# Will this change to a Trainium2 kernel pass its check?

The kernel runs 3 model parts in a row (ditxl, bertb, codegen350) on the 8 cores of one Trainium2 chip. It is written with Tile and Bass and kept as a source tree under src/, which a build step joins into one file. The check builds it, runs it in the instruction-level simulator with the race detector on, and compares the outputs with a reference. The source before the change passes.

## The change

~~~diff
--- a/src/common/sems.py
+++ b/src/common/sems.py
@@ -4,7 +4,7 @@
     "own1 sent2 own2 at_pe at_max at_row at_exp at_pv at_mix"
 ).split()
 DITXL = (
-    "w_q w_v b1_pe b1_dve rows_m rows_1 rows_d co_pe co_dve md_pe md_act md_dve md_h md_ha x_m1 x_m2 sd_st sd_ag "
+    "w_q w_v b1_pe b1_dve rows_m rows_1 rows_d co_pe co_dve md_pe md_act md_dve md_h x_m1 x_m2 sd_st sd_ag "
     "sd_act ln_nm ln_ev ln_tp qk_pe qk_act qk_dve qv_pe qv_act qt_pe qt_act qt_dve own_pe own_dve x_mix0 x_mix1 "
     "op0_pe op0_dve op0_act op1_pe op1_dve op1_act x_h2_00 x_h2_01 x_h2_02 x_h2_10 x_h2_11 x_h2_12 up_pe up_act dn_pe dn_dve x_ff_00 x_ff_01 "
     "x_ff_02 x_ff_10 x_ff_11 x_ff_12 rd_pe rd_dve ro_pe ro_act x_y0_0 x_y0_1"
--- a/src/ditxl/columns.py
+++ b/src/ditxl/columns.py
@@ -6,7 +6,7 @@
     k.pe.wait_ge(s.rows_1, 16)
     ps = k.bank(bank, dt=BF)[:, : c.M1]
     k.pe.transpose(ps, t.d_rows1[:], t.ident[: c.M1, : c.M1]).then_inc(s.b1_pe, 1)
-    k.dve.wait_ge(s.b1_pe, 1)
+    k.dve.wait_ge(s.b1_pe, 2)
     k.dve.tensor_scalar(t.d_b1[:, 9:18], ps[:, 9:18], 1.0, None, ALU.add)
     k.dve.tensor_copy(t.d_b1[:, 0:9], ps[:, 0:9]).then_inc(s.b1_dve, 1)
 def columns(k, bank):
@@ -20,6 +20,6 @@
     t, s = k.t, k.s
     k.dve.wait_ge(s.co_dve, 1)
     k.dve.tensor_copy(t.d_bm[:], t.d_cols[:, 0:36]).then_inc(s.co_dve, 1)
-    k.dve.wait_ge(s.co_dve, 2)
+    k.dve.wait_ge(s.co_dve, 4)
     k.dve.tensor_scalar(t.d_bm[:, 18:27], t.d_cols[:, 18:27], 1.0, None, ALU.add).then_inc(s.co_dve, 1)
 
--- a/src/ditxl/heads.py
+++ b/src/ditxl/heads.py
@@ -9,8 +9,8 @@
     a, s, pe = heads(k), k.s, k.pe
     tile = lambda i: (attn.s_tile(k, a, 0, i), attn.maximum(k, a, 0, i))
     bank = a.o_banks[1]
-    qkv.tokens(k)
     columns.columns(k, 4)
+    qkv.biases(k, 5)
     qkv.turn(k, 0)
     qkv.empty_turn(k, k.act, 0, 0), qkv.empty_turn(k, k.dve, 1, 0)
     qkv.turn(k, 1)
@@ -31,5 +31,5 @@
     attn.second_half(
         k, a, {("T0", 0): lambda: mod.second_sums(k, bank), ("T0", 1): lambda: mod.second_rest(k, bank),
                ("T0", 3): lambda: (columns.second_biases(k), mod.second_rows(k, bank)), ("row1",): lambda: pe.wait_ge(s.md_dve, 9),
-               **{("T1", 2 + i): lambda i=i: mod.second_sum(k, a.o_banks[0], i) for i in range(4)}})
+               })
 
--- a/src/ditxl/ln1.py
+++ b/src/ditxl/ln1.py
@@ -1,7 +1,5 @@
 from src.common.kernel import ALU
-from src.common.warm import warm
 from src.ditxl import config as c
-from src.ditxl.stats import moments, rstd
 def scale(k, j):
     t, s, dve = k.t, k.s, k.dve
     dve.wait_ge(s.sd_act, 2 * (j // 2) + 2)
@@ -23,23 +21,4 @@
     out = t.d_xT[:, :, 128 * j : 128 * j + 128]
     act.wait_ge(s.ln_tp, j + 1)
     act.copy(out, slot).then_inc(s.ln_ev, 1)
-def ln1(k, first, total):
-    moments(k, 0), moments(k, 1)
-    rstd(k, 0)
-    first()
-    moments(k, 2), moments(k, 3)
-    rstd(k, 1)
-    scale(k, 0), scale(k, 1)
-    moments(k, 4), moments(k, 5)
-    for j in range(c.NT):
-        turn(k, j)
-        warm(k, 6, 2)
-        if j >= 2:
-            scale(k, j)
-        empty(k, j)
-        if j == 1:
-            rstd(k, 2)
-        if j == 3:
-            total()
-    warm(k, 6, 6)
 
--- a/src/ditxl/mod.py
+++ b/src/ditxl/mod.py
@@ -34,50 +34,50 @@
     last.then_inc(s.md_pe, 1)
     dve.wait_ge(s.md_pe, pe_at + 1)
     dve.tensor_copy(mine[:], ps[:, :n]).then_inc(s.md_dve, 1)
+def selector(k, bank):
+    t, s, f = k.t, k.s, c.KC
+    k.dve.wait_ge(s.su_pool, IDENT + 1)
+    one = t.ident_f[:f, :f]
+    k.dve.tensor_copy(t.d_sel9[:], one.unsqueeze(1).to_broadcast([f, 8, f])).then_inc(s.b1_dve, 1)
+    k.pe.wait_ge(s.b1_dve, 1)
+    k.pe.matmul(k.bank(bank)[: 8 * f, :f], t.d_sel9[:].rearrange("f r g -> f (r g)"), one, start=True, stop=True).then_inc(s.b1_pe, 1)
+    k.dve.wait_ge(s.b1_pe, 1)
+    k.dve.tensor_copy(t.d_sel[:], k.bank(bank)[: 8 * f, :f]).then_inc(s.b1_dve, 1)
 def rows(k, ps, n, mine, out, pe_at, dve_at):
     t, s, pe, dve = k.t, k.s, k.pe, k.dve
     pe.wait_ge(s.md_dve, dve_at + 1)
-    pe.wait_ge(s.su_pool, IDENT + 1)
-    pe.matmul(ps[:n, :128], mine[:], t.ident_f[:], start=True, stop=True).then_inc(s.md_pe, 1)
+    for a in range(n // c.KC):
+        last = pe.matmul(ps[: c.KC, 128 * a : 128 * a + 128], mine[:, c.KC * a : c.KC * a + c.KC], t.ident_f[:], start=True, stop=True)
+    last.then_inc(s.md_pe, 1)
     dve.wait_ge(s.md_pe, pe_at + 2)
-    dve.tensor_copy(out[:], ps[:n, :128]).then_inc(s.md_dve, 1)
+    dve.tensor_copy(out[:].rearrange("f a n -> f (a n)"), ps[: c.KC, : 128 * (n // c.KC)]).then_inc(s.md_dve, 1)
     k.pool.wait_ge(s.md_dve, dve_at + 2)
-def total(k, bank, n, every, sem, dve_at, senders=range(8)):
+def total(k, bank, n, every, sem, dve_at):
     t, s, pe = k.t, k.s, k.pe
-    if senders[0] == 0:
-        pe.wait_ge(sem, exchange.RECV)
-        pe.wait_ge(s.md_dve, dve_at + 2)
-    for r in senders:
-        last = pe.matmul(k.bank(bank)[:, :n], every[:, r, :], t.ident_f[:n, :n], start=r == 0, stop=r == 7)
-    if senders[-1] == 7:
-        last.then_inc(s.md_pe, 1)
-def first(k, bank):
+    pe.wait_ge(sem, exchange.RECV)
+    pe.wait_ge(s.md_dve, dve_at + 2)
+    pe.wait_ge(s.b1_dve, 2)
+    for a in range(n // c.KC):
+        last = pe.matmul(k.bank(bank)[:, c.KC * a : c.KC * a + c.KC], every[:, a, :], t.d_sel[:], start=True, stop=True)
+    last.then_inc(s.md_pe, 1)
+STACK = "R b a f -> S (R b) a f"
+def first_sums(k, bank):
     t, ps = k.t, k.bank(bank)
     sums(k, ps, t.d_wm1, range(c.M1), "d_wm1")
     rest(k, ps, t.d_wm1b, c.M1, "d_wm1b", t.d_m1, 1)
-    rows(k, ps, c.M1, t.d_m1, t.d_m1r, 1, 3)
-    exchange.gather(k, t.d_m1a[:], t.d_m1r[:], k.s.x_m1, "R b f -> S b R f", k.s.sent_m1)
+def first_rows(k, bank):
+    t = k.t
+    rows(k, k.bank(bank), c.M1, t.d_m1, t.d_m1r, 1, 3)
+    exchange.gather(k, t.d_m1a[:], t.d_m1r[:], k.s.x_m1, STACK, k.s.sent_m1)
 def first_total(k, bank):
     total(k, bank, c.M1, k.t.d_m1a, k.s.x_m1, 3)
 def first_columns(k, bank):
     t, s, dve = k.t, k.s, k.dve
     ps = k.bank(bank)
     dve.wait_ge(s.md_pe, 4)
-    dve.wait_ge(s.b1_dve, 1)
+    dve.wait_ge(s.b1_dve, 3)
+    dve.tensor_add(t.d_sc1[:], ps[:, 9:18], t.d_b1[:, 9:18]).then_inc(s.md_dve, 1)
     dve.tensor_add(t.d_sh1[:], ps[:, 0:9], t.d_b1[:, 0:9]).then_inc(s.md_dve, 1)
-    dve.tensor_add(t.d_sc1[:], ps[:, 9:18], t.d_b1[:, 9:18]).then_inc(s.md_dve, 1)
-def apply_first(k):
-    t, s, dve, act = k.t, k.s, k.dve, k.act
-    dve.wait_ge(s.md_dve, 7)
-    dve.wait_ge(s.ln_ev, c.NT)
-    act.wait_ge(s.md_dve, 7)
-    act.wait_ge(s.ln_ev, c.NT)
-    for j in range(c.KC):
-        sc, sh = t.d_sc1[:, j : j + 1], t.d_sh1[:, j : j + 1]
-        if j % 3 == 2:
-            act.activation(t.d_hT[:, j, :], t.d_xT[:, j, :], ACT.Identity, bias=sh, scale=sc).then_inc(s.md_ha, 1)
-        else:
-            dve.tensor_scalar(t.d_hT[:, j, :], t.d_xT[:, j, :], sc, sh, ALU.mult, ALU.add).then_inc(s.md_h, 1)
 def second_sums(k, bank):
     sums(k, k.bank(bank), k.t.d_wm2, range(c.M2), "d_wm2")
 def second_rest(k, bank):
@@ -85,16 +85,14 @@
 def second_rows(k, bank):
     t = k.t
     rows(k, k.bank(bank), c.M2, t.d_m2, t.d_m2r, 4, 7)
-    exchange.gather(k, t.d_m2a[:], t.d_m2r[:], k.s.x_m2, "R b f -> S b R f", k.s.sent_m2)
-def second_sum(k, bank, i):
-    if i == 0:
-        k.pe.wait_ge(k.s.at_mix, 2)
-    total(k, bank, c.M2, k.t.d_m2a, k.s.x_m2, 7, range(2 * i, 2 * i + 2))
+    exchange.gather(k, t.d_m2a[:], t.d_m2r[:], k.s.x_m2, STACK, k.s.sent_m2)
+def second_total(k, bank):
+    total(k, bank, c.M2, k.t.d_m2a, k.s.x_m2, 7)
 def second_values(k, bank):
     t, s, dve = k.t, k.s, k.dve
     b = t.d_cols
     dve.wait_ge(s.md_pe, 7)
-    dve.wait_ge(s.co_dve, 3)
+    dve.wait_ge(s.co_dve, 5)
     dve.tensor_add(t.d_mod[:].rearrange("p m f -> p (m f)"), k.bank(bank)[:, : c.M2], t.d_bm[:]).then_inc(s.md_dve, 1)
     dve.wait_ge(s.md_dve, 10)
     dve.tensor_mul(t.d_mbo[:], t.d_mod[:, 0, :], b[:, c.B_O : c.B_O + 9]).then_inc(s.md_dve, 1)
--- a/src/ditxl/plan.py
+++ b/src/ditxl/plan.py
@@ -9,9 +9,9 @@
         ("d_rows", [ROWS, 128], BF, "load", "ln1"), ("d_cols", [128, ROWS], F32, "ln1", "cattn"), ("d_bm", [128, M2], F32, "ln1", "attn"),
         ("d_rows1", [M1, 128], BF, "load", "ln1"), ("d_b1", [128, M1], F32, "ln1", "ln1"), ("d_cond", [2, 128], BF, "load", "ln1"), ("d_cc", [128, 2], F32, "ln1", "ln1"),
         ("d_th", [128, 2], F32, "ln1", "ln1"), ("d_half", [128, 2], F32, "ln1", "ln1"), ("d_silu", [128, 2], BF, "ln1", "attn"),
-        ("d_m1", [128, M1], F32, "ln1", "ln1"), ("d_m1r", [M1, 128], F32, "ln1", "ln1"),
-        ("d_sh1", col, F32, "ln1", "qkv"), ("d_sc1", col, F32, "ln1", "qkv"),
-        ("d_m2", [128, M2], F32, "qkv", "attn"), ("d_m2r", [M2, 128], F32, "qkv", "attn"),
+        ("d_m1", [128, M1], F32, "ln1", "ln1"), ("d_m1r", [KC, 2, 128], F32, "ln1", "ln1"), ("d_sel9", [KC, 8, KC], F32, "load", "load"), ("d_sel", [8 * KC, KC], F32, "load", "attn"),
+        ("d_sh1", col, BF, "ln1", "qkv"), ("d_sc1", col, F32, "ln1", "qkv"),
+        ("d_m2", [128, M2], F32, "qkv", "attn"), ("d_m2r", [KC, 4, 128], F32, "qkv", "attn"), ("d_bqk", [128, 4], F32, "qkv", "qkv"), ("d_bv", [1, 144], BF, "qkv", "qkv"),
         ("d_mod", [128, 4, KC], F32, "attn", "cattn"), ("d_mbo", col, F32, "attn", "oproj"), ("d_mbd", col, F32, "attn", "cattn"),
         ("d_st", [128, NT, 3, 6], F32, "ln1", "ln1"), ("d_mv", [128, NT, 2], F32, "ln1", "ln1"), ("d_rs", [128, NT], F32, "ln1", "ln1"),
         ("d_nmax", [128, 2 * NT], BF, "attn", "attn"), ("d_rec", [128, NT, 1], F32, "attn", "attn"),
@@ -20,10 +20,10 @@
     x, at = run(at, ("d_x", [128, NT, D], BF, "load", "ln1"), ("d_xh", [128, 3, D], BF, "ln1", "ln1"))
     p, _ = run(x[0][3], ("d_pT", [128, 2, NT, T], BF, "attn", "attn"))
     qk, _ = run(x[0][3], ("d_qk", [128, NT, 288], BF, "qkv", "qkv"))
-    xt, at = run(at, ("d_xT", [128, KC, T], BF, "ln1", "ln1"), ("d_wm1", [128, 128 * M1], BF, "load", "ln1"), ("d_wm1b", [16, 128 * M1], BF, "load", "ln1"))
+    xt, at = run(at, ("d_xT", [128, KC, T], BF, "ln1", "qkv"), ("d_wm1", [128, 128 * M1], BF, "load", "ln1"), ("d_wm1b", [16, 128 * M1], BF, "load", "ln1"))
     rest, at = run(
         at,
-        ("d_hT", [128, KC, T], BF, "ln1", "qkv"), ("d_wqkv", [128, 3, KC, 144], BF, "load", "qkv"),
+        ("d_ws", [128, 3, KC, 144], BF, "ln1", "qkv"), ("d_wqkv", [128, 3, KC, 144], BF, "load", "qkv"),
         *((f"d_{n}T{h}", [128, T], BF, "load", "attn") for n in "qk" for h in range(2)), ("d_vA", [128, NT, 2, E + 1], BF, "load", "attn"),
     )
     return x + p + qk + xt + rest, at
@@ -39,7 +39,7 @@
         ("d_xb", ch, F32, "attn", f), ("d_mT", ch, BF, f, f), ("d_rb", ch, BF, f, f), ("d_c", ch, BF, f, f),
         ("d_sq", ch, BF, f, f), ("d_rstd", [128, 2, L], F32, f, f), ("d_t", ch, BF, f, f),
     )
-    blocks, _ = run(mid, ("d_m1a", [M1, 8, 128], F32, "load", "ln1"), ("d_m2a", [M2, 8, 128], F32, "load", "attn"))
+    blocks, _ = run(mid, ("d_m1a", [8 * KC, 2, 128], F32, "load", "ln1"), ("d_m2a", [8 * KC, 4, 128], F32, "load", "attn"))
     last, end = run(
         mid,
         ("d_h2", ch, BF, f, "upn"), ("d_out", [L, 2, D], BF, "upn", "cattn"), ("d_r", ch, F32, f, "cattn"), ("d_y", ch, BF, "dnc", "cattn"),
--- a/src/ditxl/qkv.py
+++ b/src/ditxl/qkv.py
@@ -1,7 +1,7 @@
 from src.common.kernel import ACT, ALU
 from src.common.stream import landed
 from src.ditxl import config as c
-TILE_BANK = (6, 7, 0, 1, 2, 3)
+TILE_BANK = (6, 7)
 V_BANK = (4, 5)
 TURN_BANK = ((6, 0), (2, 6))
 def fixed(k):
@@ -13,30 +13,60 @@
         pool.wait_ge(s.su_fix, i)
         pool.memset(out, value).then_inc(s.su_fix, 1)
 FIXED = 8
-def tokens(k):
+def weights(k):
+    t, s, dve = k.t, k.s, k.dve
+    dve.wait_ge(s.md_dve, 6)
+    dve.wait_ge(s.w_q, 16)
+    landed(k, dve, "d_wk")
+    for j in range(c.KC):
+        dve.tensor_scalar(t.d_ws[:, 0:2, j, :], t.d_wqkv[:, 0:2, j, :], t.d_sc1[:, j : j + 1], None, ALU.mult).then_inc(s.md_h, 1)
+def weights_v(k):
+    t, s, dve = k.t, k.s, k.dve
+    dve.wait_ge(s.w_v, 16)
+    for j in range(c.KC):
+        dve.tensor_scalar(t.d_ws[:, 2, j, :], t.d_wqkv[:, 2, j, :], t.d_sc1[:, j : j + 1], None, ALU.mult).then_inc(s.md_h, 1)
+def tokens(k, n):
     t, s, pe = k.t, k.s, k.pe
-    pe.wait_ge(s.w_q, 16)
-    landed(k, pe, "d_wk")
+    engine, done = ((k.act, s.qk_act), (k.dve, s.qk_dve))[n % 2]
+    pe.wait_ge(s.ln_ev, n + 1)
+    if n >= 2:
+        pe.wait_ge(done, n // 2)
+    ps = k.bank(TILE_BANK[n % 2])[:, :288]
     for j in range(c.KC):
-        pe.wait_ge((s.md_h, s.md_h, s.md_ha)[j % 3], (2 * (j // 3) + 1, 2 * (j // 3) + 2, j // 3 + 1)[j % 3])
-        for n in range(c.NT):
-            last = pe.matmul(k.bank(TILE_BANK[n])[:, :288], t.d_hT[:, j, 128 * n : 128 * n + 128], t.d_wqkv[:, 0:2, j, :], start=j == 0, stop=j == c.KC - 1)
-            if j == c.KC - 1:
-                last.then_inc(s.qk_pe, 1)
-    for n in range(c.NT):
-        engine, done = ((k.act, s.qk_act), (k.dve, s.qk_dve))[n % 2]
-        engine.wait_ge(s.qk_pe, n + 1)
-        src = k.bank(TILE_BANK[n])[:, :288]
-        (engine.copy(t.d_qk[:, n, :], src) if engine is k.act else engine.tensor_copy(t.d_qk[:, n, :], src)).then_inc(done, 1)
+        if n == 0:
+            pe.wait_ge(s.md_h, j + 1)
+        last = pe.matmul(ps, t.d_xT[:, j, 128 * n : 128 * n + 128], t.d_ws[:, 0:2, j, :], start=j == 0, stop=j == c.KC - 1)
+    last.then_inc(s.qk_pe, 1)
+    engine.wait_ge(s.qk_pe, n + 1)
+    (engine.copy(t.d_qk[:, n, :], ps) if engine is k.act else engine.tensor_copy(t.d_qk[:, n, :], ps)).then_inc(done, 1)
+def biases(k, bank):
+    t, s, pe, dve = k.t, k.s, k.pe, k.dve
+    ps = k.bank(bank)
+    pe.wait_ge(s.md_dve, 7)
+    pe.wait_ge(s.w_v, 16)
+    for i in range(2):
+        for h in range(2):
+            for j in range(c.KC):
+                at = 2 * i + h
+                pe.matmul(ps[: c.E, at : at + 1], t.d_wqkv[:, i, j, c.E * h : c.E * h + c.E], t.d_sh1[:, j : j + 1], start=j == 0, stop=j == c.KC - 1)
+    for j in range(c.KC):
+        last = pe.matmul(ps[0:1, 8:152], t.d_sh1[:, j : j + 1], t.d_wqkv[:, 2, j, :], start=j == 0, stop=j == c.KC - 1)
+    last.then_inc(s.co_pe, 1)
+    dve.wait_ge(s.co_dve, 1)
+    dve.wait_ge(s.co_pe, 2)
+    dve.tensor_add(t.d_bqk[: c.E, :], ps[: c.E, 0:4], t.d_cols[: c.E, c.B_Q : c.B_Q + 4]).then_inc(s.co_dve, 1)
+    dve.tensor_copy(t.d_bv[:], ps[0:1, 8:152]).then_inc(s.co_dve, 1)
 def v(k, u):
     t, s, pe, act = k.t, k.s, k.pe, k.act
     if u == 0:
-        pe.wait_ge(s.w_v, 16)
+        pe.wait_ge(s.md_h, 2 * c.KC)
+        pe.wait_ge(s.co_dve, 3)
     ps = k.bank(V_BANK[u])
+    pe.matmul(ps[:, :432].rearrange("p (i n) -> p i n", i=3), t.ones[0:1, :], t.d_bv[:].unsqueeze(1).to_broadcast([1, 3, 144]), start=True, stop=False, skip_group_check=True)
     for i in range(3):
         for j in range(c.KC):
             n = 128 * (3 * u + i)
-            last = pe.matmul(ps[:, 144 * i : 144 * i + 144], t.d_hT[:, j, n : n + 128], t.d_wqkv[:, 2, j, :], start=j == 0, stop=j == c.KC - 1)
+            last = pe.matmul(ps[:, 144 * i : 144 * i + 144], t.d_xT[:, j, n : n + 128], t.d_ws[:, 2, j, :], start=False, stop=j == c.KC - 1, skip_group_check=True)
     last.then_inc(s.qv_pe, 1)
     act.wait_ge(s.qv_pe, u + 1)
     act.copy(t.d_vA[:, 3 * u : 3 * u + 3, :, : c.E], ps[:, :432].rearrange("p (i h e) -> p i h e", i=3, h=2)).then_inc(s.qv_act, 1)
@@ -55,9 +85,9 @@
 def empty_turn(k, engine, i, h):
     t, s = k.t, k.s
     out = ((t.d_qT0, t.d_qT1), (t.d_kT0, t.d_kT1))[i][h][: c.E, :]
-    at = (c.B_Q, c.B_K)[i] + h
-    ps, bias = k.bank(TURN_BANK[h][i], 2)[: c.E, : c.T], t.d_cols[: c.E, at : at + 1]
-    engine.wait_ge(s.co_dve, 1)
+    at = 2 * i + h
+    ps, bias = k.bank(TURN_BANK[h][i], 2)[: c.E, : c.T], t.d_bqk[: c.E, at : at + 1]
+    engine.wait_ge(s.co_dve, 2)
     engine.wait_ge(s.su_fix, FIXED)
     engine.wait_ge(s.qt_pe, 2 * h + i + 1)
     if engine is k.act:
--- a/src/plan.py
+++ b/src/plan.py
@@ -15,8 +15,7 @@
 EARLY, MIDDLE_AT = d.early(EARLY_AT)
 D_FF, b_ff_at = d.ff(EARLY_AT)
 B_FF, c_wup_at = b.ff(b_ff_at)
-C_WUP, k0_at = c.wup(c_wup_at)
-K0, k0_end = c.key(k0_at, 0, "oproj")
+C_WUP, early_end = c.wup(c_wup_at)
 V3, _ = c.values(EARLY_AT, "bqkv", 3)
 C_RECEIVED, received_end = c.received(EARLY_AT + 9216)
 MIDDLE, ROWS_AT = d.middle(MIDDLE_AT)
@@ -36,11 +35,12 @@
 C_WDN, at = c.wdn(at)
 C_ACTS, c_acts_end = c.acts(at)
 K2, k3_at = c.key(k2_at, 2, "load")
-K3, end = c.key(k3_at, 3, "load")
+K3, k0_at = c.key(k3_at, 3, "load")
+K0, end = c.key(k0_at, 0, "load")
 PLAN = CONST + D_COLS + B_COLS + C_CONSTS + EARLY + D_FF + B_FF + C_WDN + C_WUP + V3 + C_RECEIVED + MIDDLE + V12 + B_ROWS + B_OVER_UP + V0
 PLAN += ROWS + B_ACTS + C_WO + B_FIRST + D_MOD2 + C_WQKV + C_ACTS + K0 + K1 + K2 + K3
 FREE = END - BASE - end
-assert received_end <= EARLY_AT + 2 * 6912 and k0_end <= MIDDLE_AT and over_wo_end <= ff_at and over_up_end <= ff_at + 10368
+assert received_end <= EARLY_AT + 2 * 6912 and early_end <= MIDDLE_AT and over_wo_end <= ff_at and over_up_end <= ff_at + 10368
 assert c_acts_end <= k2_at and acts_end <= FIRST_AT, (c_acts_end - k2_at, acts_end - FIRST_AT)
 assert FREE >= 0, FREE
 LOADED = {"late_f": {"c_wdn", "c_wo"}, "late_v": {"c_v0", "c_v1", "c_v2", "c_v3"}}
--- a/src/schedule.py
+++ b/src/schedule.py
@@ -13,29 +13,47 @@
 from src.plan import FIRST, LOADED, SECOND, SUM
 from src.common import exchange, setup
 from src.common.warm import warm
-from src.ditxl import columns, down, heads, ln1, load, mod, oproj, out, own, qkv, up
+from src.ditxl import columns, down, heads, ln1, load, mod, oproj, out, own, qkv, stats, up
 BF, ACT = mybir.dt.bfloat16, mybir.ActivationFunctionType
-def first_vectors(k):
-    mod.silu(k)
-    load.short_rows(k)
-    columns.first_biases(k, 6)
-    mod.first(k, 7)
-    load.late_rows(k), load.rows(k), bload.rows(k), gload.rows(k)
 def start(k):
     k.act.preload_act_table_set("exp_and_others")
     setup.constants(k)
     load.early(k)
     qkv.fixed(k)
-    mod.cond(k, 7)
+    mod.cond(k, 7), mod.selector(k, 5)
     k.act.preload_act_table_set("natural_log_exp_and_others")
-    ln1.ln1(k, lambda: first_vectors(k), lambda: mod.first_total(k, 7))
-    mod.first_columns(k, 7)
-    mod.apply_first(k)
+    mod.silu(k)
+    stats.moments(k, 0), stats.moments(k, 1), stats.rstd(k, 0)
+    load.short_rows(k)
+    columns.first_biases(k, 6)
+    stats.moments(k, 2)
+    mod.first_sums(k, 7)
+    ln1.scale(k, 0), ln1.scale(k, 1)
+    mod.first_rows(k, 7)
+    load.late_rows(k), load.rows(k), bload.rows(k), gload.rows(k)
+    for j in range(2):
+        ln1.turn(k, j), ln1.empty(k, j)
+    stats.moments(k, 3), stats.rstd(k, 1)
+    stats.moments(k, 4)
+    ln1.scale(k, 2), ln1.scale(k, 3)
+    ln1.turn(k, 2), ln1.empty(k, 2)
+    stats.moments(k, 5), stats.rstd(k, 2)
+    ln1.turn(k, 3), ln1.empty(k, 3)
+    mod.first_total(k, 7), mod.first_columns(k, 7)
+    qkv.weights(k)
+    ln1.scale(k, 4), ln1.scale(k, 5)
+    qkv.tokens(k, 0)
+    ln1.turn(k, 4), ln1.empty(k, 4)
+    qkv.tokens(k, 1)
+    ln1.turn(k, 5), ln1.empty(k, 5)
+    for n in range(2, 6):
+        qkv.tokens(k, n)
+    qkv.weights_v(k)
 def ditxl(k):
     heads.run(k)
     oproj.send_mix(k)
     own.own_rows(k, 6)
-    mod.second_values(k, 4)
+    mod.second_total(k, 4), mod.second_values(k, 4)
     own.residual(k, 6)
     oproj.turn(k, 0), oproj.project(k, 0)
     bqkv.columns(k, 7)
~~~

## Review

No result has been printed so far; the diff alone shows that the change rewrites the modulation exchange, the LN1 order, the QKV projection and the placement of K0. What do the old modulation functions in src/ditxl/mod.py wait on and increment, and in which order?

~~~text
$ cat -n src/ditxl/mod.py | sed -n '1,80p'
1	from src.common import exchange
2	from src.common.kernel import ACT, ALU, BF
3	from src.common.setup import IDENT
4	from src.common.stream import landed
5	from src.ditxl import config as c
6	def cond(k, bank):
7	    t, s = k.t, k.s
8	    k.pe.wait_ge(s.su_pool, IDENT)
9	    k.pe.wait_ge(s.rows_m, 32)
10	    ps = k.bank(bank, dt=BF)[:, :2]
11	    k.pe.transpose(ps, t.d_cond[:], t.ident[:2, :2]).then_inc(s.md_pe, 1)
12	    k.dve.wait_ge(s.md_pe, 1)
13	    k.dve.tensor_copy(t.d_cc[:], ps).then_inc(s.md_dve, 1)
14	    k.act.wait_ge(s.md_dve, 1)
15	    k.act.activation(t.d_th[:], t.d_cc[:], ACT.Tanh, scale=0.5).then_inc(s.md_act, 1)
16	    k.dve.wait_ge(s.md_dve, 1)
17	    k.dve.tensor_scalar(t.d_half[:], t.d_cc[:], 0.5, None, ALU.mult).then_inc(s.md_dve, 1)
18	def silu(k):
19	    t, s = k.t, k.s
20	    k.dve.wait_ge(s.md_dve, 2)
21	    k.dve.wait_ge(s.md_act, 1)
22	    k.dve.scalar_tensor_tensor(t.d_silu[:], t.d_th[:], 1.0, t.d_half[:], ALU.add, ALU.mult).then_inc(s.md_dve, 1)
23	def sums(k, ps, w, blocks, load):
24	    t, s, pe = k.t, k.s, k.pe
25	    landed(k, pe, load)
26	    pe.wait_ge(s.md_dve, 3)
27	    for b in blocks:
28	        pe.matmul(ps[:, b : b + 1], w[:, 128 * b : 128 * b + 128], t.d_silu[:, 0:1], start=b == 0, stop=False, skip_group_check=True)
29	def rest(k, ps, w, n, load, mine, pe_at):
30	    t, s, pe, dve = k.t, k.s, k.pe, k.dve
31	    landed(k, pe, load)
32	    for b in range(n):
33	        last = pe.matmul(ps[:, b : b + 1], w[:, 128 * b : 128 * b + 128], t.d_silu[:16, 1:2], start=False, stop=True, skip_group_check=True)
34	    last.then_inc(s.md_pe, 1)
35	    dve.wait_ge(s.md_pe, pe_at + 1)
36	    dve.tensor_copy(mine[:], ps[:, :n]).then_inc(s.md_dve, 1)
37	def rows(k, ps, n, mine, out, pe_at, dve_at):
38	    t, s, pe, dve = k.t, k.s, k.pe, k.dve
39	    pe.wait_ge(s.md_dve, dve_at + 1)
40	    pe.wait_ge(s.su_pool, IDENT + 1)
41	    pe.matmul(ps[:n, :128], mine[:], t.ident_f[:], start=True, stop=True).then_inc(s.md_pe, 1)
42	    dve.wait_ge(s.md_pe, pe_at + 2)
43	    dve.tensor_copy(out[:], ps[:n, :128]).then_inc(s.md_dve, 1)
44	    k.pool.wait_ge(s.md_dve, dve_at + 2)
45	def total(k, bank, n, every, sem, dve_at, senders=range(8)):
46	    t, s, pe = k.t, k.s, k.pe
47	    if senders[0] == 0:
48	        pe.wait_ge(sem, exchange.RECV)
49	        pe.wait_ge(s.md_dve, dve_at + 2)
50	    for r in senders:
51	        last = pe.matmul(k.bank(bank)[:, :n], every[:, r, :], t.ident_f[:n, :n], start=r == 0, stop=r == 7)
52	    if senders[-1] == 7:
53	        last.then_inc(s.md_pe, 1)
54	def first(k, bank):
55	    t, ps = k.t, k.bank(bank)
56	    sums(k, ps, t.d_wm1, range(c.M1), "d_wm1")
57	    rest(k, ps, t.d_wm1b, c.M1, "d_wm1b", t.d_m1, 1)
58	    rows(k, ps, c.M1, t.d_m1, t.d_m1r, 1, 3)
59	    exchange.gather(k, t.d_m1a[:], t.d_m1r[:], k.s.x_m1, "R b f -> S b R f", k.s.sent_m1)
60	def first_total(k, bank):
61	    total(k, bank, c.M1, k.t.d_m1a, k.s.x_m1, 3)
62	def first_columns(k, bank):
63	    t, s, dve = k.t, k.s, k.dve
64	    ps = k.bank(bank)
65	    dve.wait_ge(s.md_pe, 4)
66	    dve.wait_ge(s.b1_dve, 1)
67	    dve.tensor_add(t.d_sh1[:], ps[:, 0:9], t.d_b1[:, 0:9]).then_inc(s.md_dve, 1)
68	    dve.tensor_add(t.d_sc1[:], ps[:, 9:18], t.d_b1[:, 9:18]).then_inc(s.md_dve, 1)
69	def apply_first(k):
70	    t, s, dve, act = k.t, k.s, k.dve, k.act
71	    dve.wait_ge(s.md_dve, 7)
72	    dve.wait_ge(s.ln_ev, c.NT)
73	    act.wait_ge(s.md_dve, 7)
74	    act.wait_ge(s.ln_ev, c.NT)
75	    for j in range(c.KC):
76	        sc, sh = t.d_sc1[:, j : j + 1], t.d_sh1[:, j : j + 1]
77	        if j % 3 == 2:
78	            act.activation(t.d_hT[:, j, :], t.d_xT[:, j, :], ACT.Identity, bias=sh, scale=sc).then_inc(s.md_ha, 1)
79	        else:
80	            dve.tensor_scalar(t.d_hT[:, j, :], t.d_xT[:, j, :], sc, sh, ALU.mult, ALU.add).then_inc(s.md_h, 1)
~~~

src/ditxl/mod.py lines 6 to 80 gave the md_pe and md_dve counts of cond to apply_first. Hazards so far: counts of md_dve, co_dve and b1_dve, xT lifetime, bank sharing. Where do the DITXL tiles lie and for which phases?

~~~text
$ cat -n src/ditxl/plan.py | sed -n '1,54p'
1	from concourse import mybir
2	from src.common.arena import run
3	from src.ditxl.config import D, E, KC, L, M1, M2, NT, ROWS, T
4	BF, F32 = mybir.dt.bfloat16, mybir.dt.float32
5	def columns(at):
6	    col = [128, KC]
7	    return run(
8	        at,
9	        ("d_rows", [ROWS, 128], BF, "load", "ln1"), ("d_cols", [128, ROWS], F32, "ln1", "cattn"), ("d_bm", [128, M2], F32, "ln1", "attn"),
10	        ("d_rows1", [M1, 128], BF, "load", "ln1"), ("d_b1", [128, M1], F32, "ln1", "ln1"), ("d_cond", [2, 128], BF, "load", "ln1"), ("d_cc", [128, 2], F32, "ln1", "ln1"),
11	        ("d_th", [128, 2], F32, "ln1", "ln1"), ("d_half", [128, 2], F32, "ln1", "ln1"), ("d_silu", [128, 2], BF, "ln1", "attn"),
12	        ("d_m1", [128, M1], F32, "ln1", "ln1"), ("d_m1r", [M1, 128], F32, "ln1", "ln1"),
13	        ("d_sh1", col, F32, "ln1", "qkv"), ("d_sc1", col, F32, "ln1", "qkv"),
14	        ("d_m2", [128, M2], F32, "qkv", "attn"), ("d_m2r", [M2, 128], F32, "qkv", "attn"),
15	        ("d_mod", [128, 4, KC], F32, "attn", "cattn"), ("d_mbo", col, F32, "attn", "oproj"), ("d_mbd", col, F32, "attn", "cattn"),
16	        ("d_st", [128, NT, 3, 6], F32, "ln1", "ln1"), ("d_mv", [128, NT, 2], F32, "ln1", "ln1"), ("d_rs", [128, NT], F32, "ln1", "ln1"),
17	        ("d_nmax", [128, 2 * NT], BF, "attn", "attn"), ("d_rec", [128, NT, 1], F32, "attn", "attn"),
18	    )
19	def early(at):
20	    x, at = run(at, ("d_x", [128, NT, D], BF, "load", "ln1"), ("d_xh", [128, 3, D], BF, "ln1", "ln1"))
21	    p, _ = run(x[0][3], ("d_pT", [128, 2, NT, T], BF, "attn", "attn"))
22	    qk, _ = run(x[0][3], ("d_qk", [128, NT, 288], BF, "qkv", "qkv"))
23	    xt, at = run(at, ("d_xT", [128, KC, T], BF, "ln1", "ln1"), ("d_wm1", [128, 128 * M1], BF, "load", "ln1"), ("d_wm1b", [16, 128 * M1], BF, "load", "ln1"))
24	    rest, at = run(
25	        at,
26	        ("d_hT", [128, KC, T], BF, "ln1", "qkv"), ("d_wqkv", [128, 3, KC, 144], BF, "load", "qkv"),
27	        *((f"d_{n}T{h}", [128, T], BF, "load", "attn") for n in "qk" for h in range(2)), ("d_vA", [128, NT, 2, E + 1], BF, "load", "attn"),
28	    )
29	    return x + p + qk + xt + rest, at
30	def second_mod(at):
31	    return run(at, ("d_wm2", [128, 128 * M2], BF, "load", "attn"), ("d_wm2b", [16, 128 * M2], BF, "load", "attn"))
32	def middle(at):
33	    return run(at, ("d_wo", [128, KC, D], BF, "load", "oproj"), ("d_wup", [128, KC, 576], BF, "load", "boproj"), ("d_wdn", [128, 5, D], BF, "load", "cqkv"))
34	def rows(at):
35	    ch, f = [128, 2, KC, L], "oproj"
36	    first, mid = run(
37	        at,
38	        ("d_mix", [128, NT, 144], BF, "attn", "attn"), ("d_mr", [L, 2, 8, 144], BF, "load", f), ("d_xo", [2 * L, D], BF, "load", f),
39	        ("d_xb", ch, F32, "attn", f), ("d_mT", ch, BF, f, f), ("d_rb", ch, BF, f, f), ("d_c", ch, BF, f, f),
40	        ("d_sq", ch, BF, f, f), ("d_rstd", [128, 2, L], F32, f, f), ("d_t", ch, BF, f, f),
41	    )
42	    blocks, _ = run(mid, ("d_m1a", [M1, 8, 128], F32, "load", "ln1"), ("d_m2a", [M2, 8, 128], F32, "load", "attn"))
43	    last, end = run(
44	        mid,
45	        ("d_h2", ch, BF, f, "upn"), ("d_out", [L, 2, D], BF, "upn", "cattn"), ("d_r", ch, F32, f, "cattn"), ("d_y", ch, BF, "dnc", "cattn"),
46	    )
47	    return first + blocks + last, end
48	def ff(at):
49	    every = [128, 8, KC, L]
50	    return run(
51	        at,
52	        ("d_h2a0", every, BF, "oproj", "upn"), ("d_pr0", every, BF, "oproj", "upn"), ("d_h2a1", every, BF, "oproj", "boproj"),
53	        ("d_hid", [128, 5, 384], BF, "upc", "cqkv"), ("d_part", every, BF, "dnc", "cattn"), ("d_pr1", every, BF, "oproj", "cattn"),
54	    )
~~~

src/ditxl/plan.py lines 20 to 22 start d_pT and d_qk at x[0][3], likely the start of d_x, so d_qk may share bytes with d_x while LN1 still runs. How does src/common/arena.py compute the fourth field of each entry?

~~~text
$ grep -rnE . src/common/arena.py
1:from types import SimpleNamespace
2:from concourse import mybir
3:BASE, END = 16512, 229344
4:BANK = 512
5:BANKS = 8
6:PHASES = ["load", "ln1", "qkv", "attn", "oproj", "upc", "dnc", "upn", "bqkv", "battn", "dnn", "nout", "boproj", "bup", "bdn", "bout", "cqkv", "cattn", "cout"]
7:SIZE = {mybir.dt.bfloat16: 2, mybir.dt.float32: 4}
8:def nbytes(shape, dtype):
9:    n = SIZE[dtype]
10:    for d in shape[1:]:
11:        n *= d
12:    return -(-n // 32) * 32
13:def run(at, *entries):
14:    plan = []
15:    for name, shape, dtype, first, last in entries:
16:        plan.append((name, shape, dtype, at, first, last))
17:        at += nbytes(shape, dtype)
18:    return plan, at
19:def check(plan):
20:    rows = [(n, o, o + nbytes(s, d), PHASES.index(a), PHASES.index(z)) for n, s, d, o, a, z in plan]
21:    for i, (n, o, e, a, z) in enumerate(rows):
22:        assert BASE + e <= END and a <= z, (n, e)
23:        for m, p, f, b, y in rows[:i]:
24:            assert e <= p or f <= o or z < b or y < a, f"{n} and {m} share bytes in one phase"
25:def place_all(nc, plan):
26:    check(plan)
27:    return SimpleNamespace(**{n: nc.alloc_sbuf_tensor_at(n, list(s), d, offset=BASE + o) for n, s, d, o, _, _ in plan})
~~~

src/common/arena.py lines 13 to 27 show static addresses and a build check by phase names, so d_qk lies on d_x from its first byte, and that build check does not order the engines. How does the gather in src/common/exchange.py pass the new pattern?

~~~text
$ cat -n src/common/exchange.py | sed -n '1,44p'
1	from concourse.replica_groups import CoreAddress, get_dma_mask_from_physical, logical_to_physical_core_id
2	RECV = 16
3	SENT = 16
4	TO0 = 4
5	LAST = {"sent": 2, "sent_m1": 1, "sent_m2": 1, "sent_mix": 2, "sent_h2": 3, "sent_h2b": 3, "sent_hand": 2, "sent_bmix": 1, "sent_hc": 1, "sent_ff": 6, "sent_x1": 1, "sent_pair": 1}
6	def all_sent(k, engine):
7	    for name, n in LAST.items():
8	        engine.wait_ge(getattr(k.s, name), n * SENT)
9	def gather(k, every, mine, sem, pattern, sent=None):
10	    k.pool.remote_dma_broadcast_einops(every, mine, sem, sent or k.s.sent, repeat=pattern)
11	def scatter(k, every, mine, sem, pattern, sent=None):
12	    k.pool.remote_dma_broadcast_einops(every, mine, sem, sent or k.s.sent, rearrange=pattern)
13	def to_pair(k, sends):
14	    for arm in k.pool.switch_core_id(n=128):
15	        there = logical_to_physical_core_id(arm.logical ^ 1)
16	        mask = get_dma_mask_from_physical(logical_to_physical_core_id(arm.logical), there)
17	        assert bin(mask).count("1") == RECV
18	        peer = CoreAddress.from_physical(there)
19	        for dst, src, sem, sent, waits in sends:
20	            for w, n in waits:
21	                k.pool.wait_ge(w, n)
22	            k.pool.remote_dma(dst, src, sem, sent, peer.pnc, peer.rid, mask)
23	def to_rank0(k, dst_of, src, sem, sent, own):
24	    for arm in k.pool.switch_core_id(n=128):
25	        rank = arm.logical % 8
26	        if rank == 0:
27	            k.pool.dma_start(dst_of(0), src).then_inc(own, 16)
28	            continue
29	        here = logical_to_physical_core_id(arm.logical)
30	        there = logical_to_physical_core_id(arm.logical - rank)
31	        mask, engines = get_dma_mask_from_physical(here, there), 0
32	        for bit in range(16):
33	            if mask >> bit & 1 and bin(engines).count("1") < TO0:
34	                engines |= 1 << bit
35	        peer = CoreAddress.from_physical(there)
36	        k.pool.remote_dma(dst_of(rank), src, sem, sent, peer.pnc, peer.rid, engines)
37	def wait_rank0(engine, sems, sends, sent, own):
38	    for arm in engine.switch_core_id(n=128):
39	        if arm.logical % 8:
40	            engine.wait_ge(sent, sends * TO0)
41	            continue
42	        engine.wait_ge(own, 16 * sends)
43	        for sem in sems:
44	            engine.wait_ge(sem, 7 * TO0)
~~~

src/common/exchange.py lines 9 to 10 pass the string as repeat to remote_dma_broadcast_einops on the pool queue; the meaning of R, S and of a grouped axis is not shown there. Where does the library define it?

~~~text
$ grep -rnE 'remote_dma_broadcast_einops|def _?einops|repeat=|\bS\b.*\bR\b.*->|R b' lib/concourse
(library or docs, not printed)
~~~

The grep showed bass.py line 811 for the definition and mesh.py line 262 with a repeat pattern that groups the sender axis R with the leading axis of the block, so such a grouping has precedent. In src/ditxl/heads.py, which banks and which waits stand around qkv.turn, qkv.v, second_sums and second_half?

~~~text
$ cat -n src/ditxl/heads.py | sed -n '1,34p'
1	from src.common import attn
2	from src.ditxl import config as c
3	from src.ditxl import columns, mod, qkv
4	def heads(k):
5	    t = k.t
6	    zero = dict(pe=0, max=0, row=0, exp=0, pv=0, mix=0)
7	    return attn.Heads(c.NT, c.E, c.AUG, c.SCALE, (0, 2, 6), (4, 5), (t.d_qT0, t.d_qT1), (t.d_kT0, t.d_kT1), t.d_vA, t.d_pT, t.d_nmax, t.d_rec, t.d_mix, zero)
8	def run(k):
9	    a, s, pe = heads(k), k.s, k.pe
10	    tile = lambda i: (attn.s_tile(k, a, 0, i), attn.maximum(k, a, 0, i))
11	    bank = a.o_banks[1]
12	    qkv.tokens(k)
13	    columns.columns(k, 4)
14	    qkv.turn(k, 0)
15	    qkv.empty_turn(k, k.act, 0, 0), qkv.empty_turn(k, k.dve, 1, 0)
16	    qkv.turn(k, 1)
17	    qkv.empty_turn(k, k.act, 0, 1), qkv.empty_turn(k, k.act, 1, 1)
18	    pe.wait_ge(s.qt_dve, 1)
19	    tile(0)
20	    pe.wait_ge(s.qt_act, 2)
21	    tile(1)
22	    pe.wait_ge(s.qt_act, 3)
23	    tile(2)
24	    pe.wait_ge(s.co_dve, 1)
25	    qkv.v(k, 0)
26	    tile(3), tile(4), tile(5)
27	    qkv.v(k, 1)
28	    attn.row(k, a, 0, 0)
29	    attn.empty_row(k, a, 0, 0, k.act)
30	    pe.wait_ge(s.qv_act, 2)
31	    attn.second_half(
32	        k, a, {("T0", 0): lambda: mod.second_sums(k, bank), ("T0", 1): lambda: mod.second_rest(k, bank),
33	               ("T0", 3): lambda: (columns.second_biases(k), mod.second_rows(k, bank)), ("row1",): lambda: pe.wait_ge(s.md_dve, 9),
34	               **{("T1", 2 + i): lambda i=i: mod.second_sum(k, a.o_banks[0], i) for i in range(4)}})
~~~

In src/ditxl/ln1.py, what do scale, turn and empty read and write, and on which counts do they wait?

~~~text
$ cat -n src/ditxl/ln1.py | sed -n '1,44p'
1	from src.common.kernel import ALU
2	from src.common.warm import warm
3	from src.ditxl import config as c
4	from src.ditxl.stats import moments, rstd
5	def scale(k, j):
6	    t, s, dve = k.t, k.s, k.dve
7	    dve.wait_ge(s.sd_act, 2 * (j // 2) + 2)
8	    if j >= 3:
9	        dve.wait_ge(s.ln_tp, j - 2)
10	    dve.tensor_scalar(t.d_xh[:, j % 3, :], t.d_x[:, j, :], t.d_mv[:, j, 0:1], t.d_rs[:, j : j + 1], ALU.subtract, ALU.mult).then_inc(s.ln_nm, 1)
11	def turn(k, j):
12	    t, s, pe = k.t, k.s, k.pe
13	    pe.wait_ge(s.ln_nm, j + 1)
14	    if j >= 2:
15	        pe.wait_ge(s.ln_ev, j - 1)
16	    slot, xh = k.bank(3 * (j % 2), 3), t.d_xh[:, j % 3, :]
17	    for f in range(c.KC):
18	        last = pe.matmul(slot[:, 128 * f : 128 * f + 128], xh[:, 128 * f : 128 * f + 128], t.ident[:], start=True, stop=True)
19	    last.then_inc(s.ln_tp, 1)
20	def empty(k, j):
21	    t, s, act = k.t, k.s, k.act
22	    slot = k.bank(3 * (j % 2), 3)[:, : 128 * c.KC].rearrange("p (f n) -> p f n", n=128)
23	    out = t.d_xT[:, :, 128 * j : 128 * j + 128]
24	    act.wait_ge(s.ln_tp, j + 1)
25	    act.copy(out, slot).then_inc(s.ln_ev, 1)
26	def ln1(k, first, total):
27	    moments(k, 0), moments(k, 1)
28	    rstd(k, 0)
29	    first()
30	    moments(k, 2), moments(k, 3)
31	    rstd(k, 1)
32	    scale(k, 0), scale(k, 1)
33	    moments(k, 4), moments(k, 5)
34	    for j in range(c.NT):
35	        turn(k, j)
36	        warm(k, 6, 2)
37	        if j >= 2:
38	            scale(k, j)
39	        empty(k, j)
40	        if j == 1:
41	            rstd(k, 2)
42	        if j == 3:
43	            total()
44	    warm(k, 6, 6)
~~~

In src/ditxl/stats.py, which semaphores do moments and rstd increment and await?

~~~text
$ cat -n src/ditxl/stats.py | sed -n '1,19p'
1	from src.common.kernel import ACT
2	from src.common.setup import IDENT
3	from src.common.stream import landed
4	def moments(k, j):
5	    t, s, dve = k.t, k.s, k.dve
6	    landed(k, dve, f"d_x{j}")
7	    for b in range(3):
8	        dve.bn_stats(t.d_st[:, j, b, :], t.d_x[:, j, 384 * b : 384 * b + 384]).then_inc(s.sd_st, 1)
9	    dve.wait_ge(s.sd_st, 3 * j + 3)
10	    dve.bn_aggr(t.d_mv[:, j, :], t.d_st[:, j, :, :]).then_inc(s.sd_ag, 1)
11	def rstd(k, p):
12	    t, s, act = k.t, k.s, k.act
13	    out = t.d_rs[:, 2 * p : 2 * p + 2]
14	    if p == 0:
15	        act.wait_ge(s.su_pool, IDENT + 3)
16	    act.wait_ge(s.sd_ag, 2 * p + 2)
17	    act.activation(out, t.d_mv[:, 2 * p : 2 * p + 2, 1], ACT.Ln, bias=t.eps6[:]).then_inc(s.sd_act, 1)
18	    act.wait_ge(s.sd_act, 2 * p + 1)
19	    act.activation(out, out, ACT.Exp, scale=-0.5).then_inc(s.sd_act, 1)
~~~

In src/ditxl/qkv.py, what do turn, empty_turn and fixed read, write and await?

~~~text
$ cat -n src/ditxl/qkv.py | sed -n '1,66p'
1	from src.common.kernel import ACT, ALU
2	from src.common.stream import landed
3	from src.ditxl import config as c
4	TILE_BANK = (6, 7, 0, 1, 2, 3)
5	V_BANK = (4, 5)
6	TURN_BANK = ((6, 0), (2, 6))
7	def fixed(k):
8	    t, s, pool = k.t, k.s, k.pool
9	    todo = [(t.d_vA[:, :, :, c.E : c.E + 1], 1.0)] + [(v[64:128, :], 0.0) for v in (t.d_qT0, t.d_kT0, t.d_qT1, t.d_kT1)]
10	    todo += [(v[c.AUG : c.AUG + 1, :], 1.0) for v in (t.d_kT0, t.d_kT1)] + [(t.d_wdn[64:, 4, :], 0.0)]
11	    pool.wait_ge(s.su_pool, 9)
12	    for i, (out, value) in enumerate(todo):
13	        pool.wait_ge(s.su_fix, i)
14	        pool.memset(out, value).then_inc(s.su_fix, 1)
15	FIXED = 8
16	def tokens(k):
17	    t, s, pe = k.t, k.s, k.pe
18	    pe.wait_ge(s.w_q, 16)
19	    landed(k, pe, "d_wk")
20	    for j in range(c.KC):
21	        pe.wait_ge((s.md_h, s.md_h, s.md_ha)[j % 3], (2 * (j // 3) + 1, 2 * (j // 3) + 2, j // 3 + 1)[j % 3])
22	        for n in range(c.NT):
23	            last = pe.matmul(k.bank(TILE_BANK[n])[:, :288], t.d_hT[:, j, 128 * n : 128 * n + 128], t.d_wqkv[:, 0:2, j, :], start=j == 0, stop=j == c.KC - 1)
24	            if j == c.KC - 1:
25	                last.then_inc(s.qk_pe, 1)
26	    for n in range(c.NT):
27	        engine, done = ((k.act, s.qk_act), (k.dve, s.qk_dve))[n % 2]
28	        engine.wait_ge(s.qk_pe, n + 1)
29	        src = k.bank(TILE_BANK[n])[:, :288]
30	        (engine.copy(t.d_qk[:, n, :], src) if engine is k.act else engine.tensor_copy(t.d_qk[:, n, :], src)).then_inc(done, 1)
31	def v(k, u):
32	    t, s, pe, act = k.t, k.s, k.pe, k.act
33	    if u == 0:
34	        pe.wait_ge(s.w_v, 16)
35	    ps = k.bank(V_BANK[u])
36	    for i in range(3):
37	        for j in range(c.KC):
38	            n = 128 * (3 * u + i)
39	            last = pe.matmul(ps[:, 144 * i : 144 * i + 144], t.d_hT[:, j, n : n + 128], t.d_wqkv[:, 2, j, :], start=j == 0, stop=j == c.KC - 1)
40	    last.then_inc(s.qv_pe, 1)
41	    act.wait_ge(s.qv_pe, u + 1)
42	    act.copy(t.d_vA[:, 3 * u : 3 * u + 3, :, : c.E], ps[:, :432].rearrange("p (i h e) -> p i h e", i=3, h=2)).then_inc(s.qv_act, 1)
43	def turn(k, h):
44	    t, s, pe = k.t, k.s, k.pe
45	    pe.wait_ge(s.qk_act, 3)
46	    pe.wait_ge(s.qk_dve, 3)
47	    for i in range(2):
48	        if (h, i) == (1, 1):
49	            pe.wait_ge(s.qt_act, 1)
50	        ps = k.bank(TURN_BANK[h][i], 2)
51	        for n in range(c.NT):
52	            at = 144 * i + c.E * h
53	            last = pe.matmul(ps[: c.E, 128 * n : 128 * n + 128], t.d_qk[:, n, at : at + c.E], t.ident[:], start=True, stop=True)
54	        last.then_inc(s.qt_pe, 1)
55	def empty_turn(k, engine, i, h):
56	    t, s = k.t, k.s
57	    out = ((t.d_qT0, t.d_qT1), (t.d_kT0, t.d_kT1))[i][h][: c.E, :]
58	    at = (c.B_Q, c.B_K)[i] + h
59	    ps, bias = k.bank(TURN_BANK[h][i], 2)[: c.E, : c.T], t.d_cols[: c.E, at : at + 1]
60	    engine.wait_ge(s.co_dve, 1)
61	    engine.wait_ge(s.su_fix, FIXED)
62	    engine.wait_ge(s.qt_pe, 2 * h + i + 1)
63	    if engine is k.act:
64	        engine.activation(out, ps, ACT.Identity, bias=bias).then_inc(s.qt_act, 1)
65	    else:
66	        engine.tensor_scalar(out, ps, bias, None, ALU.add).then_inc(s.qt_dve, 1)
~~~

The files and the diff showed one engine behind md_h, and second_sum waiting at_mix 2 at bank 4. Which lines of src/ name the touched semaphores?

~~~text
$ grep -rnE 'md_ha?\b|co_dve|co_pe|b1_dve|b1_pe|\bqk_pe|ln_ev|qv_pe|at_mix|\bw_v\b|\bw_q\b' src
src/ditxl/columns.py:8:    k.pe.transpose(ps, t.d_rows1[:], t.ident[: c.M1, : c.M1]).then_inc(s.b1_pe, 1)
src/ditxl/columns.py:9:    k.dve.wait_ge(s.b1_pe, 1)
src/ditxl/columns.py:11:    k.dve.tensor_copy(t.d_b1[:, 0:9], ps[:, 0:9]).then_inc(s.b1_dve, 1)
src/ditxl/columns.py:16:    k.pe.transpose(ps, t.d_rows[:], t.ident[: c.ROWS, : c.ROWS]).then_inc(s.co_pe, 1)
src/ditxl/columns.py:17:    k.dve.wait_ge(s.co_pe, 1)
src/ditxl/columns.py:18:    k.dve.tensor_copy(t.d_cols[:], ps).then_inc(s.co_dve, 1)
src/ditxl/columns.py:21:    k.dve.wait_ge(s.co_dve, 1)
src/ditxl/columns.py:22:    k.dve.tensor_copy(t.d_bm[:], t.d_cols[:, 0:36]).then_inc(s.co_dve, 1)
src/ditxl/columns.py:23:    k.dve.wait_ge(s.co_dve, 2)
src/ditxl/columns.py:24:    k.dve.tensor_scalar(t.d_bm[:, 18:27], t.d_cols[:, 18:27], 1.0, None, ALU.add).then_inc(s.co_dve, 1)
src/ditxl/mod.py:66:    dve.wait_ge(s.b1_dve, 1)
src/ditxl/mod.py:72:    dve.wait_ge(s.ln_ev, c.NT)
src/ditxl/mod.py:74:    act.wait_ge(s.ln_ev, c.NT)
src/ditxl/mod.py:78:            act.activation(t.d_hT[:, j, :], t.d_xT[:, j, :], ACT.Identity, bias=sh, scale=sc).then_inc(s.md_ha, 1)
src/ditxl/mod.py:80:            dve.tensor_scalar(t.d_hT[:, j, :], t.d_xT[:, j, :], sc, sh, ALU.mult, ALU.add).then_inc(s.md_h, 1)
src/ditxl/mod.py:91:        k.pe.wait_ge(k.s.at_mix, 2)
src/ditxl/mod.py:97:    dve.wait_ge(s.co_dve, 3)
src/ditxl/own.py:6:    pe.wait_ge(s.at_mix, 4)
src/ditxl/load.py:13:    k.act.dma_start(t.d_wqkv[:, 0], g("w_q")).then_inc(k.s.w_q, 16)
src/ditxl/load.py:17:    k.pool.dma_start(k.t.d_wqkv[:, 2], g).then_inc(k.s.w_v, 16)
src/ditxl/qkv.py:18:    pe.wait_ge(s.w_q, 16)
src/ditxl/qkv.py:21:        pe.wait_ge((s.md_h, s.md_h, s.md_ha)[j % 3], (2 * (j // 3) + 1, 2 * (j // 3) + 2, j // 3 + 1)[j % 3])
src/ditxl/qkv.py:25:                last.then_inc(s.qk_pe, 1)
src/ditxl/qkv.py:28:        engine.wait_ge(s.qk_pe, n + 1)
src/ditxl/qkv.py:34:        pe.wait_ge(s.w_v, 16)
src/ditxl/qkv.py:40:    last.then_inc(s.qv_pe, 1)
src/ditxl/qkv.py:41:    act.wait_ge(s.qv_pe, u + 1)
src/ditxl/qkv.py:60:    engine.wait_ge(s.co_dve, 1)
src/ditxl/heads.py:24:    pe.wait_ge(s.co_dve, 1)
src/ditxl/ln1.py:15:        pe.wait_ge(s.ln_ev, j - 1)
src/ditxl/ln1.py:25:    act.copy(out, slot).then_inc(s.ln_ev, 1)
src/ditxl/oproj.py:11:    k.pool.wait_ge(s.at_mix, 4)
src/schedule.py:76:    k.pe.wait_ge(k.s.at_mix, 8)
src/common/attn.py:95:        dve.wait_ge(s.at_mix, a.b["mix"] + 2)
src/common/attn.py:96:    dve.reciprocal(a.rec[:], o[:, :, a.e : a.e + 1]).then_inc(s.at_mix, 1)
src/common/attn.py:97:    dve.wait_ge(s.at_mix, a.b["mix"] + 2 * h + 1)
src/common/attn.py:98:    dve.tensor_mul(a.mix[:, :, a.e * h : a.e * h + a.e], o[:, :, : a.e], a.rec[:].to_broadcast([128, n, a.e])).then_inc(s.at_mix, 1)
src/common/sems.py:4:    "own1 sent2 own2 at_pe at_max at_row at_exp at_pv at_mix"
src/common/sems.py:7:    "w_q w_v b1_pe b1_dve rows_m rows_1 rows_d co_pe co_dve md_pe md_act md_dve md_h md_ha x_m1 x_m2 sd_st sd_ag "
src/common/sems.py:8:    "sd_act ln_nm ln_ev ln_tp qk_pe qk_act qk_dve qv_pe qv_act qt_pe qt_act qt_dve own_pe own_dve x_mix0 x_mix1 "
(42 lines in all)
~~~

The list showed one engine behind each of b1_pe, b1_dve, co_pe and co_dve. src/ditxl/own.py line 6 puts PE behind at_mix 4, which covers bank 4 for second_total; the co_dve waiters were listed, and those that need later counts are renumbered in the change. On which queues and after which waits do w_q, w_v, d_wk and the rows load in src/ditxl/load.py?

~~~text
$ cat -n src/ditxl/load.py | sed -n '1,52p'
1	from src.common import exchange
2	from src.common.stream import issue, issue_by_rank, landed, parts
3	from src.ditxl import config as c
4	def early(k):
5	    t, act, g = k.t, k.act, lambda n: k.ins["ditxl_" + n]
6	    act.wait_ge(k.s.su_pool, 1)
7	    act.dma_start(t.d_cond[0:1, :], g("cond")[:, 0:128]).then_inc(k.s.rows_m, 16)
8	    act.dma_start(t.d_cond[1:2, :16], g("cond")[:, 128:144]).then_inc(k.s.rows_m, 16)
9	    act.dma_start(t.d_rows1[:], g("b_mod")[0 : 2 * c.D].rearrange("(n p) -> n p", p=128)).then_inc(k.s.rows_1, 16)
10	def short_rows(k):
11	    t, g = k.t, lambda n: k.ins["ditxl_" + n].rearrange("(k p) n -> p k n", p=128)
12	    landed(k, k.act, "d_x3")
13	    k.act.dma_start(t.d_wqkv[:, 0], g("w_q")).then_inc(k.s.w_q, 16)
14	def late_rows(k):
15	    g = k.ins["ditxl_w_v"].rearrange("(k p) n -> p k n", p=128)
16	    k.pool.wait_ge(k.s.sent_m1, exchange.SENT)
17	    k.pool.dma_start(k.t.d_wqkv[:, 2], g).then_inc(k.s.w_v, 16)
18	def rows(k):
19	    t, pool, g = k.t, k.pool, lambda n: k.ins["ditxl_" + n]
20	    pool.wait_ge(k.s.su_pool, 2)
21	    r = t.d_rows
22	    whole = lambda at, v, n: pool.dma_start(r[at : at + n, :], v.rearrange("(n p) -> n p", p=128)).then_inc(k.s.rows_d, 16)
23	    for i, n in ((c.B_Q, "q"), (c.B_K, "k")):
24	        pool.dma_start(r[i : i + 2, : c.E], g("b_" + n).rearrange("(h e) -> h e", e=c.E)).then_inc(k.s.rows_d, 16)
25	    whole(c.B_MOD, g("b_mod")[2 * c.D :], 36)
26	    whole(c.B_V, g("b_v"), 9)
27	    whole(c.B_O, g("b_o"), 9)
28	    whole(c.B_DOWN, g("b_down"), 9)
29	    whole(c.B_UP, g("b_up")[0:512], 4)
30	    pool.dma_start(r[c.B_UP + 4 : c.B_UP + 5, :64], g("b_up")[512:576].rearrange("(n p) -> n p", p=64)).then_inc(k.s.rows_d, 16)
31	ROW_DMAS = 8
32	def first(k):
33	    t, g = k.t, lambda n: k.ins["ditxl_" + n]
34	    x, wm, one = g("x").rearrange("(p j) d -> p j d", j=c.NT), g("w_mod"), 128 * c.M1
35	    tile = lambda j: issue(k, f"d_x{j}", (t.d_x[:, j, :], x[:, j, :]))
36	    tile(0), tile(1)
37	    issue(k, "d_wm1", (t.d_wm1[:], wm[0:128, :one]))
38	    issue(k, "d_wm1b", (t.d_wm1b[:], wm[128:144, :one]))
39	    for j in range(2, c.NT):
40	        tile(j)
41	    k.sp.wait_ge(k.s.sent_m1, exchange.SENT)
42	    issue(k, "d_wk", (t.d_wqkv[:, 1], g("w_k").rearrange("(k p) n -> p k n", p=128)))
43	def second(k):
44	    t, g = k.t, lambda n: k.ins["ditxl_" + n]
45	    kp = lambda w: w.rearrange("(k p) n -> p k n", p=128)
46	    wm, one, wdn = g("w_mod"), 128 * c.M1, kp(g("w_down")[0:512, :])
47	    xr = g("x").rearrange("(h r l) d -> r h l d", h=2, r=8)
48	    issue(k, "d_wm2", (t.d_wm2[:], wm[0:128, one:]), (t.d_wm2b[:], wm[128:144, one:]))
49	    issue(k, "d_wo", *parts(t.d_wo, kp(g("w_o")), 2))
50	    issue_by_rank(k, "d_xo", k.s.rows_1, 16, 2, lambda r: [(t.d_xo[c.L * h : c.L * (h + 1), :], xr[r, h]) for h in range(2)])
51	    issue(k, "d_wup", *parts(t.d_wup, kp(g("w_up")), 3))
52	    issue(k, "d_wdn", *parts(t.d_wdn[:, :4, :], wdn, 2), (t.d_wdn[:64, 4, :], g("w_down")[512:576, :]))
~~~

The loads showed w_q on ACT, w_v on pool after sent_m1 and d_wk on SP after sent_m1, so no load needs weights first. DITXL's own constants are still open. Which values have T, D, KC, ROWS, B_Q, B_K and AUG in src/ditxl/config.py, and do B_K and B_Q lie two apart?

~~~text
$ grep -rnE = src/ditxl/config.py
1:D, T, E, FF = 1152, 768, 72, 4608
2:KC = 9
3:NT = 6
4:SCALE = 0.11785113
5:EPS = 1e-6
6:HID = 576
7:CHUNKS = [128, 128, 128, 128, 64]
8:L = 48
9:HALVES = (1, 0)
10:PIECES = 3
11:AUG = 96
12:M1, M2 = 18, 36
13:B_MOD, B_O, B_DOWN, B_V, B_UP, B_Q, B_K, ROWS = 0, 36, 45, 54, 63, 68, 70, 72
~~~

B_K is B_Q plus 2, and d_qk lies on d_x rows 0 and 1. The diff leaves md_pe 7 and md_dve 10 in second_values unchanged; acceptance of the stacked gather word rests on the mesh.py pattern and stays open. Does the changed kernel pass?

## Verdict

1. The change scales the q, k and v weights instead of d_xT, adds shift biases, starts tokens during LN1, stacks exchanged rows on partitions, and moves K0.
2. d_qk lies on d_x rows 0 and 1 (3456 bytes). Previously md_h and ln_ev ordered this. Now tokens(0) waits md_h, incremented after scale 0 and 1 on DVE; scale 4 and 5 read bytes from 9216 on. Closed.
3. d_xT stays live until v; d_pT ends at byte 18432 of the region and d_xT starts at 20736. Closed.
4. Counts: b1_dve 1, 2, 3; co_dve 1 to 5; md_dve 6 is d_sc1, 7 is d_sh1. DVE makes these increments, and the waiters that need later counts are renumbered. Closed.
5. Banks: bank 5 is freed by ln_nm 2, ln_ev 6, then co_dve 3; bank 7 by md_h; bank 4 by at_mix 4 in own.py line 6. Closed.
6. Blocking: w_v and d_wk wait for sent_m1, which needs md_dve 5, ahead of weights. PE, ACT and DVE orders form no cycle. Closed.
7. The heaviest remaining risk is the stacked gather word: mesh.py line 262 has the like, but its encoding was not read. It stays open and weighs as likely accepted, as does bfloat16 rounding of d_sh1 and d_ws.

Forecast: passes.

## The check

~~~text
tile_stack_ditxl_bertb_codegen350.py: 43 modules, 1936 lines
Relative error of output 0 in the simulator: 2.536e-03
Relative error of output 1 in the simulator: 5.822e-03
Relative error of output 2 in the simulator: 7.348e-03
1 passed
~~~

## What the pass rests on

The check passed with relative errors up to 7.348e-03, so the gather word, left open before, was accepted in that run. The guard chosen is the md_h wait of tokens in src/ditxl/qkv.py, the direct wait of the PE products of tokens(0) for the DVE weight scaling. Does the kernel fail once that wait alone is gone?

The md_h wait inside tokens, taken for n equal to 0, keeps PE from reading d_ws[:, 0:2, j, :] before DVE has written the scaled weights of chunk j. PE stands directly behind first_total there, while DVE must still form d_sc1 and scale nine chunks. PE's other wait in tokens(0) concerns d_xT through ln_ev. Without the md_h wait PE should read bytes of d_ws that nothing has written yet, and the read check should stop it.

~~~diff
--- a/src/ditxl/qkv.py
+++ b/src/ditxl/qkv.py
@@ -33,8 +33,6 @@
         pe.wait_ge(done, n // 2)
     ps = k.bank(TILE_BANK[n % 2])[:, :288]
     for j in range(c.KC):
-        if n == 0:
-            pe.wait_ge(s.md_h, j + 1)
         last = pe.matmul(ps, t.d_xT[:, j, 128 * n : 128 * n + 128], t.d_ws[:, 0:2, j, :], start=j == 0, stop=j == c.KC - 1)
     last.then_inc(s.qk_pe, 1)
     engine.wait_ge(s.qk_pe, n + 1)
~~~

Bad read: the simulator should stop at a PE matmul of tokens(0) with an uninitialized read of d_ws.

~~~text
tile_stack_ditxl_bertb_codegen350.py: 43 modules, 1934 lines
E   concourse.bass_interp.WorkerFailure: Worker process crashed during simulation: 2 (exit code 1), 3 (exit code 1), 6 (exit code 1), 7 (exit code 1), 8 (exit code 1)
E   Worker 2 raised RuntimeError: Attempt to read data for sbuf tensor timed_kernel/d_ws_146 (id: 58) accessed memory that's uninitialized [len(self.mem_ids) = 161]
E   caused by RuntimeError: in instruction I-1774: OpDebugInfo(OpDebugInfoData { op_name: None, tensorizer_id: None, filename: Some("tile_stack_ditxl_bertb_codegen350.py"), lineno: Some(1277), bass_funcname: Some("ditxl_qkv__tokens"), kernel_name: Some("test_tile_stack_ditxl_bertb_codegen350:timed_kernel"), 
E   (The other workers' errors are in this exception's `raised`, and on stderr.)
1 failed
~~~

## Why

In the changed src/ditxl/qkv.py, weights scales the q and k parts of d_wqkv into d_ws on DVE and increments md_h once per chunk; tokens(0) makes PE wait for md_h j + 1 before its product with chunk j. The changed kernel passed. With that wait alone removed, worker 2 raised an uninitialized read of d_ws in ditxl_qkv__tokens; the printed line names neither the token tile nor the chunk. The runs do not isolate the other guards, such as the renumbered co_dve and b1_dve waits or the order of d_qk and d_x.

In the source before and in the version that passed, the PE products of tokens stood behind waits for increments attached to the writes of their scaled operand, d_hT or d_ws; the version without that wait failed on an uninitialized read of d_ws.

Read before the verdict: src/ditxl/mod.py:1-80, src/ditxl/plan.py:1-54, src/common/exchange.py:1-44, src/ditxl/heads.py:1-34, src/ditxl/ln1.py:1-44, src/ditxl/stats.py:1-19, src/ditxl/qkv.py:1-66, src/ditxl/load.py:1-52.
